# Will this change to a Trainium2 kernel pass its check?

The kernel runs 3 model parts in a row (bitnet, griffin, tinyllama) on the 8 cores of one Trainium2 chip. It is written with Tile and Bass and kept as a source tree under src/, which a build step joins into one file. The check builds it, runs it in the instruction-level simulator with the race detector on, and compares the outputs with a reference. The source before the change passes.

## The change

~~~diff
--- a/src/bitnet/plan.py
+++ b/src/bitnet/plan.py
@@ -1,6 +1,7 @@
 from src.bitnet.config import HIDDEN_TILES, OWN, OWN_HIDDEN, T, TILES
 from src.common.base import BF, F32, P
 from src.common.norms import rstd_plan
+from src.common.stream import weight_plan
 PLAN = [
     *[(f"b_x{t}", [P, 2560], BF, 0, 0) for t in range(3)],
     *[(f"b_junk{t}", [P, 2560], BF, 0, 0) for t in range(3)],
@@ -15,13 +16,14 @@
     ("b_scaled_sign", [P, 1], F32, 0, 1),
     ("b_hT", [P, TILES, T], BF, 0, 1),
     *[(f"b_{n}_{use}", [P, T], F32, 1, 1) for n in ("cos", "sin") for use in "qk"],
-    ("b_wkv", [P, 2, TILES, 80], BF, 0, 1),
-    ("b_wq", [P, TILES, OWN], BF, 0, 1),
-    ("b_wo", [P, TILES, OWN], BF, 0, 3),
-    ("b_wg", [P, TILES, OWN_HIDDEN], BF, 1, 4),
-    ("b_wu", [P, TILES, OWN_HIDDEN], BF, 1, 4),
-    ("b_wd", [P, HIDDEN_TILES, OWN], BF, 2, 5),
+    ("b_wkv_0", [P, 2, TILES, 80], BF, 0, 1),
+    *weight_plan("b_wq", TILES, OWN, 4, 0, 1),
+    *weight_plan("b_wo", TILES, OWN, 4, 0, 3),
+    *weight_plan("b_wg", TILES, OWN_HIDDEN, 4, 1, 4),
+    *weight_plan("b_wu", TILES, OWN_HIDDEN, 4, 1, 4),
+    *weight_plan("b_wd", HIDDEN_TILES, OWN, 3, 2, 5),
     ("b_xT", [P, 3, T], BF, 1, 3),
+    *[(f"b_kvT{i}", [P, T], BF, 1, 1) for i in range(2)],
     ("b_kv_mine", [P, 3, 160], BF, 1, 1),
     ("b_kv_raw", [P, 8, 480], BF, 1, 1),
     ("b_kv", [P, 3, 2, 640], BF, 1, 2),
@@ -45,8 +47,8 @@
     *[(f"b_hid_mine{i}", [P, T], BF, 4, 5) for i in range(4)],
     *[(f"b_hid{i}", [P, 8, T], BF, 4, 5) for i in range(4)],
     ("b_y", [P, 3, T], BF, 5, 8),
-    ("b_y_mine", [P, 3, OWN], BF, 6, 7),
-    ("b_y_all", [P, 3, 8, 256], BF, 7, 9),
-    ("b_y_shared", [P, 3, 8, 128], BF, 7, 9),
+    ("b_y_mine", [P, 3, OWN], BF, 6, 9),
+    ("b_y_all", [P, 3, 8, 256], BF, 8, 10),
+    ("b_y_shared", [P, 3, 8, 128], BF, 8, 10),
 ]
 
--- a/src/bitnet/qkv.py
+++ b/src/bitnet/qkv.py
@@ -4,17 +4,22 @@
 from src.common.rope import rotate
 from src.common.transpose import evacuate, transpose
 def keys_values(k, hT, weights):
-    banks = [k.arena.bank("kv") for _ in TOKENS]
+    banks, out = [k.arena.bank("kv") for _ in range(2)], []
     for j in range(TILES):
-        for (t0, n), ps in zip(TOKENS, banks):
-            out = ps[:n, 0 : 2 * KV_SHARE].rearrange("p (s c) -> p s c", s=2)
-            k.nc.tensor.matmul(out, hT[:, j, t0 : t0 + n], weights[:, :, j, :], start=j == 0, stop=j == TILES - 1)
-    return banks
-def send_keys_values(k, ex, banks, rstd, raw):
+        for s, ps in enumerate(banks):
+            k.nc.tensor.matmul(ps[:KV_SHARE, 0:T], weights.tiles[0][:, s, j, :], hT[:, j, :], start=j == 0, stop=j == TILES - 1)
+    for s, ps in enumerate(banks):
+        out.append(k.tile(f"b_kvT{s}"))
+        evacuate(k, out[s][:KV_SHARE, :], ps[:KV_SHARE, 0:T], engine=("act", "dve")[s])
+    return out
+def send_keys_values(k, ex, turned, rstd, raw):
     mine = k.tile("b_kv_mine")
     k.nc.gpsimd.memset(mine[64:128, 2, :], 0.0)
-    for t, (_, n) in enumerate(TOKENS):
-        evacuate(k, mine[:n, t, :], banks[t][:n, 0 : 2 * KV_SHARE], rstd[:n, t : t + 1], engine=("act", "dve", "act")[t])
+    for t, (t0, n) in enumerate(TOKENS):
+        ps = k.arena.half("kvt")
+        for s in range(2):
+            transpose(k, ps[:n, s * KV_SHARE : (s + 1) * KV_SHARE], turned[s][:KV_SHARE, t0 : t0 + n])
+        evacuate(k, mine[:n, t, :], ps[:n, 0 : 2 * KV_SHARE], rstd[:n, t : t + 1], engine=("act", "dve", "act")[t])
     ex.gather(raw[:], mine[:].rearrange("p t c -> p (t c)"))
 def order_keys_values(k, raw):
     out = k.tile("b_kv")
--- a/src/bitnet/weights.py
+++ b/src/bitnet/weights.py
@@ -1,29 +1,26 @@
 from src.bitnet.config import OWN, TILES
-from src.common.stream import column_parts
+from src.common.stream import by_rows
 TWO, SHARED = 256, 2048
-def keys_values(k, tile):
-    for s, name in enumerate(("bitnet_w_k", "bitnet_w_v")):
-        yield [(tile[:, s], k.ins[name].rearrange("(p k) c -> p k c", k=TILES))]
-def query_columns(k, tile):
-    w = k.ins["bitnet_w_q"].rearrange("(p k) c -> p k c", k=TILES)
-    for first in range(0, TILES, 5):
-        rows = slice(first, first + 5)
-        yield [(tile[:, rows, 0:TWO], w[:, rows, k.rank.own(TWO)]), (tile[:, rows, TWO:OWN], w[:, rows, k.rank.shared(128, SHARED)])]
-def model_columns(weight, parts):
-    def pieces(k, tile):
+def keys_values(k):
+    def pairs(tile):
+        names = ("bitnet_w_k", "bitnet_w_v")
+        return [(tile[:, s], k.ins[n].rearrange("(p k) c -> p k c", k=TILES)) for s, n in enumerate(names)]
+    return [pairs]
+def model_columns(weight, parts, **how):
+    def load(k):
         w = k.ins[weight]
-        return column_parts(tile, [(0, w[:, k.rank.own(TWO)]), (TWO, w[:, k.rank.shared(128, SHARED)])], parts)
-    return pieces
+        return by_rows([(0, w[:, k.rank.own(TWO)]), (TWO, w[:, k.rank.shared(128, SHARED)])], parts, **how)
+    return load
 def hidden_columns(weight, parts):
-    def pieces(k, tile):
+    def load(k):
         w = k.ins[weight]
         shared = w[:, k.rank.at(k.rank.pid * 3 // 8 * 128 + 3072, 128)]
-        return column_parts(tile, [(0, w[:, k.rank.own(OWN)]), (OWN, shared)], parts)
-    return pieces
+        return by_rows([(0, w[:, k.rank.own(OWN)]), (OWN, shared)], parts)
+    return load
 LOADS = [
     ("b_wkv", keys_values),
-    ("b_wq", query_columns),
-    ("b_wo", model_columns("bitnet_w_o", 2)),
+    ("b_wq", model_columns("bitnet_w_q", 4, pattern="(p k) c -> p k c", k=TILES)),
+    ("b_wo", model_columns("bitnet_w_o", 4)),
     ("b_wg", hidden_columns("bitnet_w_gate", 4)),
     ("b_wu", hidden_columns("bitnet_w_up", 4)),
     ("b_wd", model_columns("bitnet_w_down", 3)),
--- a/src/common/arena.py
+++ b/src/common/arena.py
@@ -28,6 +28,8 @@
         assert len(self.entries) == len(entries), "two entries of one name"
         self.top = place(list(self.entries.values()))
         self.count = 0
+    def born(self, name: str) -> int:
+        return self.entries[f"{name}_0"].born
     def tile(self, name: str):
         e = self.entries.pop(name)
         return self.sbuf.tile(e.shape, e.dtype, name=name, tag=name, offset=e.offset)
@@ -36,4 +38,6 @@
         return self.psum.tile([P, 512 if dtype == F32 else 1024], dtype, name=f"{name}_{self.count}", tag="bank")
     def half(self, name: str):
         return self.bank(name, BF)
+def usage(entries) -> list[int]:
+    return [sum(e.size for e in entries if e.born <= s <= e.dies) for s in range(14)]
 
--- a/src/common/linear.py
+++ b/src/common/linear.py
@@ -5,7 +5,7 @@
     def add(self, k, sources, last):
         for n, (tile, moving) in enumerate(sources):
             stop = last and n == len(sources) - 1
-            k.nc.tensor.matmul(self.view, self.weights[:, tile, self.columns], moving, start=not self.started, stop=stop, skip_group_check=self.shared)
+            k.nc.tensor.matmul(self.view, self.weights(tile, self.columns), moving, start=not self.started, stop=stop, skip_group_check=self.shared)
             self.started = True
 def project(k, view, weights, columns, sources):
     Output(view, weights, columns).add(k, sources, True)
--- a/src/common/stream.py
+++ b/src/common/stream.py
@@ -1,9 +1,20 @@
-RING = 24
+from src.common.base import BF, P
+RING = 40
+def weight_plan(name, tiles, columns, parts, born, dies):
+    return [(f"{name}_{i}", [P, n, columns], BF, born, dies) for i, (_, n) in enumerate(cut(tiles, parts))]
+def cut(tiles, parts):
+    step = -(-tiles // parts)
+    return [(first, min(step, tiles - first)) for first in range(0, tiles, step)]
+class Weight:
+    def __init__(self, tiles, step):
+        self.tiles, self.step = tiles, step
+    def __call__(self, tile, columns=slice(None)):
+        return self.tiles[tile // self.step][:, tile % self.step, columns]
 class Stream:
     def __init__(self, k, loads):
-        self.k, self.tiles, self.count = k, {}, 0
+        self.k, self.done, self.count = k, {}, 0
         self.sems = [k.tc.alloc_semaphore(f"stream{i}") for i in range(RING)]
-        self.loads = [(k.arena.entries[name].born, name, parts) for name, parts in loads]
+        self.loads = [(k.arena.born(name), name, parts) for name, parts in loads]
     def issue(self, tile, pairs):
         k, sem = self.k, self.sems[self.count % RING]
         self.count += 1
@@ -11,27 +22,26 @@
             for out, in_ in pairs:
                 k.nc.sync.dma_start(out=out, in_=in_).then_inc(sem, 16)
     def load(self, name, parts):
-        tile = self.tiles[name] = self.k.tile(name)
-        for pairs in parts(self.k, tile):
-            self.issue(tile, pairs)
-        return tile
+        makers = parts(self.k)
+        tiles = [self.k.tile(f"{name}_{i}") for i in range(len(makers))]
+        for tile, pairs in zip(tiles, makers):
+            self.issue(tile, pairs(tile))
+        self.done[name] = Weight(tiles, tiles[0].shape[1])
     def load_next(self, name):
         [(_, _, parts)] = [x for x in self.loads if x[1] == name]
         self.loads = [x for x in self.loads if x[1] != name]
-        return self.load(name, parts)
+        self.load(name, parts)
     def step(self, now: int):
         for born, name, parts in [x for x in self.loads if x[0] <= now]:
             self.load(name, parts)
         self.loads = [x for x in self.loads if x[0] > now]
     def __getitem__(self, name: str):
-        return self.tiles[name]
-def column_parts(tile, pieces, parts):
-    views = [(at, v.rearrange("(k p) c -> p k c", p=128), v.shape[1]) for at, v in pieces]
-    n = views[0][1].shape[1]
-    step = -(-n // parts)
-    for first in range(0, n, step):
-        rows = slice(first, min(n, first + step))
-        yield [(tile[:, rows, at : at + width], v[:, rows, :]) for at, v, width in views]
+        return self.done[name]
+def by_rows(pieces, parts, pattern="(k p) c -> p k c", **sizes):
+    views = [(at, v.rearrange(pattern, **(sizes or dict(p=P))), v.shape[1]) for at, v in pieces]
+    def part(first, n):
+        return lambda tile: [(tile[:, :, at : at + width], v[:, first : first + n, :]) for at, v, width in views]
+    return [part(first, n) for first, n in cut(views[0][1].shape[1], parts)]
 def sliced(weight, parts):
-    return lambda k, tile: column_parts(tile, [(0, k.ins[weight][:, :])], parts)
+    return lambda k: by_rows([(0, k.ins[weight][:, :])], parts)
 
--- a/src/griffin/plan.py
+++ b/src/griffin/plan.py
@@ -1,16 +1,17 @@
 from src.common.base import BF, F32, P
 from src.common.norms import rstd_plan
+from src.common.stream import weight_plan
 from src.griffin.config import OWN, OWN_HIDDEN, T
 TWO, FOUR = range(2), range(4)
 PLAN = [
-    ("g_wu", [P, 16, OWN], BF, 3, 6),
-    ("g_wy", [P, 16, OWN], BF, 3, 6),
-    ("g_wr", [P, 16, OWN], BF, 4, 7),
-    ("g_wi", [P, 16, OWN], BF, 4, 7),
-    ("g_wo", [P, 16, OWN], BF, 5, 8),
-    ("g_wg", [P, 16, OWN_HIDDEN], BF, 5, 9),
-    ("g_wup", [P, 16, OWN_HIDDEN], BF, 6, 9),
-    ("g_wd", [P, 32, OWN], BF, 6, 10),
+    *weight_plan("g_wu", 16, OWN, 2, 3, 6),
+    *weight_plan("g_wy", 16, OWN, 2, 3, 6),
+    *weight_plan("g_wr", 16, OWN, 2, 4, 7),
+    *weight_plan("g_wi", 16, OWN, 2, 4, 7),
+    *weight_plan("g_wo", 16, OWN, 2, 5, 8),
+    *weight_plan("g_wg", 16, OWN_HIDDEN, 4, 5, 9),
+    *weight_plan("g_wup", 16, OWN_HIDDEN, 4, 6, 9),
+    *weight_plan("g_wd", 32, OWN, 4, 6, 10),
     ("g_rate", [P, 2], F32, 3, 7),
     ("g_half_b", [P, 4], F32, 3, 7),
     *[(f"g_x_mine{i}", [P, T], BF, 5, 6) for i in TWO],
--- a/src/tinyllama/attend.py
+++ b/src/tinyllama/attend.py
@@ -1,5 +1,6 @@
 from src.common.base import AF, OP, P, X
 from src.common.transpose import evacuate, transpose
+from src.tinyllama.cache import values_of
 from src.tinyllama.config import GROUP_HEADS, HEAD, KEYS, MINE, PAIRS, PAST, ROW_TILES, TILES
 def place_queries(k, roped, blocks, kT):
     nc = k.nc
@@ -56,8 +57,7 @@
         columns = slice(16 * pair, 16 * pair + 16)
         both = slice(2 * pair, 2 * pair + 2)
         for j in range(TILES):
-            values = past[:, pair, j, :, :].rearrange("p b e -> p (b e)")
-            k.nc.tensor.matmul(ps[:, columns], values, pT[:, j, columns], start=j == 0, stop=False)
+            k.nc.tensor.matmul(ps[:, columns], values_of(past, pair, j), pT[:, j, columns], start=j == 0, stop=False)
         values = v_row[:, both, :].rearrange("o b e -> o (b e)")
         k.nc.tensor.matmul(ps[:, columns], values, new[:, columns], start=False, stop=True)
     out = k.tile("t_mix_mine")
--- a/src/tinyllama/cache.py
+++ b/src/tinyllama/cache.py
@@ -1,12 +1,14 @@
 from src.common.base import P
 from src.common.transpose import evacuate, transpose
 from src.tinyllama.config import PAIRS, PAST, TILES
+def values_of(past, pair, j):
+    return past.tiles[pair // 4][:, pair % 4, j, :, :].rearrange("p b e -> p (b e)")
 def turn_keys(k, past):
     out = k.tile("t_kT")
     for pair in range(PAIRS):
         ps = k.arena.half("kT")
         for j in range(TILES):
-            transpose(k, ps[:, j * P : (j + 1) * P], past[:, pair, j, :, :].rearrange("p b e -> p (b e)"))
+            transpose(k, ps[:, j * P : (j + 1) * P], values_of(past, pair, j))
         evacuate(k, out[:, pair, 0:PAST], ps[:, 0:PAST])
     return out
 def query_blocks(k):
--- a/src/tinyllama/plan.py
+++ b/src/tinyllama/plan.py
@@ -1,11 +1,12 @@
 from src.common.base import BF, F32, P
+from src.common.stream import weight_plan
 from src.tinyllama.config import KEYS, MINE, OWN, PAIRS, SEQUENCES, TILES
 PLAN = [
-    ("t_wq", [P, 16, 512], BF, 9, 11),
-    ("t_wkv", [P, 16, 128], BF, 9, 11),
-    ("t_wo", [P, 16, OWN], BF, 10, 13),
-    ("t_kp", [P, PAIRS, TILES, 2, 64], BF, 7, 10),
-    ("t_vp", [P, PAIRS, TILES, 2, 64], BF, 8, 12),
+    *weight_plan("t_wq", 16, 512, 2, 9, 11),
+    *weight_plan("t_wkv", 16, 128, 1, 9, 11),
+    *weight_plan("t_wo", 16, OWN, 1, 10, 13),
+    *[(f"t_kp_{i}", [P, 4, TILES, 2, 64], BF, 7, 10) for i in range(3)],
+    *[(f"t_vp_{i}", [P, 4, TILES, 2, 64], BF, 8, 12) for i in range(3)],
     ("t_kT", [P, PAIRS, KEYS], BF, 7, 12),
     ("t_angle_row", [1, 2, 64], BF, 0, 4),
     ("t_angle_bf", [MINE, 2, 64], F32, 4, 11),
--- a/src/tinyllama/qkv.py
+++ b/src/tinyllama/qkv.py
@@ -24,7 +24,7 @@
     psq, pskv = k.arena.bank("tq"), k.arena.bank("tkv")
     for out, w in ((psq[:MINE, 0:512], wq), (pskv[:MINE, 0:128], wkv)):
         for tile in range(16):
-            k.nc.tensor.matmul(out, x[:, tile // 2, tile % 2, :], w[:, tile, :], start=tile == 0, stop=tile == 15)
+            k.nc.tensor.matmul(out, x[:, tile // 2, tile % 2, :], w(tile), start=tile == 0, stop=tile == 15)
     return psq, pskv
 def scale_rows(k, psq, pskv, scale):
     nc, qk, v = k.nc, k.tile("t_qk"), k.tile("t_v_new")
--- a/src/tinyllama/weights.py
+++ b/src/tinyllama/weights.py
@@ -1,13 +1,16 @@
-from src.common.stream import column_parts, sliced
+from src.common.stream import by_rows, sliced
 from src.tinyllama.config import PAIRS
-def keys_values(k, tile):
-    return column_parts(tile, [(0, k.ins["tinyllama_w_k"][:, :]), (64, k.ins["tinyllama_w_v"][:, :])], 1)
+PAST_PARTS = 3
+def keys_values(k):
+    return by_rows([(0, k.ins["tinyllama_w_k"][:, :]), (64, k.ins["tinyllama_w_v"][:, :])], 1)
 def past(weight):
-    def parts(k, tile):
+    def load(k):
         view = k.ins[weight].rearrange("b o (p j) e -> p (b o) j e", j=5)
-        for first in range(0, 2 * PAIRS, 8):
-            yield [(tile[:, b // 2, :, b % 2, :], view[:, b]) for b in range(first, first + 8)]
-    return parts
+        pairs = PAIRS // PAST_PARTS
+        def part(first):
+            return lambda tile: [(tile[:, b // 2, :, b % 2, :], view[:, 2 * first + b]) for b in range(2 * pairs)]
+        return [part(first) for first in range(0, PAIRS, pairs)]
+    return load
 LOADS = [
     ("t_kp", past("tinyllama_k_past")),
     ("t_vp", past("tinyllama_v_past")),
--- a/src/tinyllama/wo.py
+++ b/src/tinyllama/wo.py
@@ -18,7 +18,7 @@
         for h in range(4):
             tile = 4 * head + h
             x = both[:, head, h].rearrange("p b s -> p (b s)")
-            nc.tensor.matmul(ps[:SEQUENCES, 0:OWN], x, weights[:, tile, :], start=tile == 0, stop=tile == 15)
+            nc.tensor.matmul(ps[:SEQUENCES, 0:OWN], x, weights(tile), start=tile == 0, stop=tile == 15)
     nc.vector.tensor_tensor(y[:], ps[:SEQUENCES, 0:OWN], residual[:], op=OP.add)
     every = k.tile("t_y_all")
     with exchange(k, [every]) as ex:
~~~

## Review

The change splits weight tiles into parts, raises RING to 40 and moves lifetimes in the bitnet plan. Which files make up src/, so that the users of these tiles can be followed?

~~~text
$ wc -l src/*
    1 src/NAME
   26 src/bitnet/angles.py
   52 src/bitnet/attend.py
   17 src/bitnet/config.py
   59 src/bitnet/embed.py
   44 src/bitnet/ffn.py
   51 src/bitnet/plan.py
   50 src/bitnet/qkv.py
   25 src/bitnet/result.py
   30 src/bitnet/weights.py
   14 src/bitnet/wo.py
  206 src/build.py
   38 src/common/arena.py
   14 src/common/base.py
   32 src/common/consts.py
   17 src/common/exchange.py
   22 src/common/handover.py
   19 src/common/kernel.py
   19 src/common/linear.py
   46 src/common/norms.py
   10 src/common/rope.py
    6 src/common/softmax.py
   36 src/common/stream.py
   16 src/common/transpose.py
   28 src/common/vectors.py
   37 src/griffin/branches.py
    8 src/griffin/config.py
   43 src/griffin/ffn.py
   38 src/griffin/gates.py
   45 src/griffin/plan.py
   20 src/griffin/result.py
   11 src/griffin/weights.py
   15 src/main.py
  160 src/schedule.py
   15 src/tinyllama/angles.py
   79 src/tinyllama/attend.py
   15 src/tinyllama/cache.py
   13 src/tinyllama/config.py
   35 src/tinyllama/plan.py
   44 src/tinyllama/qkv.py
   17 src/tinyllama/weights.py
   26 src/tinyllama/wo.py
 1499 total
~~~

The list shows 42 files, with src/schedule.py at 160 lines and src/common/arena.py at 38. How does src/common/arena.py place tiles by their born and dies steps, and how are the PSUM banks allotted?

~~~text
$ cat -n src/common/arena.py | sed -n '1,38p'
1	from src.common.base import BF, F32, P, size_of
2	LIMIT = 207 * 1024
3	class Entry:
4	    def __init__(self, name, shape, dtype, born, dies):
5	        self.name, self.shape, self.dtype, self.born, self.dies = name, list(shape), dtype, born, dies
6	        size = size_of(dtype)
7	        for n in shape[1:]:
8	            size *= n
9	        self.size = -(-size // 32) * 32
10	        self.offset = None
11	def place(entries: list[Entry], limit: int = LIMIT) -> int:
12	    top, done = 0, []
13	    for e in sorted(entries, key=lambda e: (-e.size, e.born, e.name)):
14	        spot = 0
15	        for other in sorted((o for o in done if o.born <= e.dies and e.born <= o.dies), key=lambda o: o.offset):
16	            if other.offset - spot >= e.size:
17	                break
18	            spot = max(spot, other.offset + other.size)
19	        e.offset = spot
20	        done.append(e)
21	        top = max(top, spot + e.size)
22	    assert top <= limit, f"SBUF plan needs {top} bytes a partition, {limit} are there"
23	    return top
24	class Arena:
25	    def __init__(self, sbuf, psum, entries: list[tuple]):
26	        self.sbuf, self.psum = sbuf, psum
27	        self.entries = {e[0]: Entry(*e) for e in entries}
28	        assert len(self.entries) == len(entries), "two entries of one name"
29	        self.top = place(list(self.entries.values()))
30	        self.count = 0
31	    def tile(self, name: str):
32	        e = self.entries.pop(name)
33	        return self.sbuf.tile(e.shape, e.dtype, name=name, tag=name, offset=e.offset)
34	    def bank(self, name: str, dtype=F32):
35	        self.count += 1
36	        return self.psum.tile([P, 512 if dtype == F32 else 1024], dtype, name=f"{name}_{self.count}", tag="bank")
37	    def half(self, name: str):
38	        return self.bank(name, BF)
~~~

The function place in arena.py lets two tiles share bytes when their born..dies ranges do not meet, and every PSUM tile uses the one tag "bank". At which real steps do lines 80 to 160 of src/schedule.py issue the loads and use b_y_mine, b_y_all and b_y_shared?

~~~text
$ cat -n src/schedule.py | sed -n '80,159p'
80	    chunks = [k.tile(f"b_mix{i}") for i in range(3)]
81	    with exchange(k, chunks) as ex:
82	        attend.attend(k, ex, chunks, queries, keys, every, pair)
83	    w.step(3)
84	    handover = HandOver(k, ("b_x1_mine", "b_sq", "b_x1g", "b_row", "b_rows"), 3)
85	    with exchange(k, handover.outs) as ex:
86	        x1 = wo.output_projection(k, ex, handover, chunks, w["b_wo"], xT)
87	    k.prepared = gates.prepare(k)
88	    w.step(4)
89	    k.tiny_tables = tangles.spread(k, k.tiny_row)
90	    hidden = [k.tile(f"b_hid{i}") for i in range(4)]
91	    with exchange(k, hidden) as ex:
92	        rstd = Rstd(k, "b_n2", handover.rows, BITNET_D, power=1)
93	        ffn.up(k, ex, hidden, handover.chunks, rstd, w["b_wg"], w["b_wu"])
94	    w.step(5)
95	    handover = HandOver(k, ("g_x_mine", "g_sq", "g_x", "g_row", "g_rows"), 2)
96	    with exchange(k, handover.outs) as ex:
97	        def done(i, y):
98	            if i < 2:
99	                handover.send(ex, i, y[:, i, 0:256], k.vectors("griffin_g_a", i), k.consts.ones[:])
100	            if i == 1:
101	                handover.send_squares(ex)
102	        y = ffn.down(k, hidden, w["b_wd"], x1, done)
103	    return y, handover
104	def griffin_layer(k, y0, handover):
105	    w = k.stream
106	    x = [y0[:, i, 0:256] for i in range(2)]
107	    w.step(6)
108	    gathered = [k.tile(f"g_u{i}") for i in range(2)]
109	    with exchange(k, gathered) as ex:
110	        rstd = Rstd(k, "g_n1", handover.rows, GRIFFIN_D)
111	        own_u, side = branches.branches(k, ex, gathered, handover.chunks, rstd, w["g_wu"], w["g_wy"])
112	    out0 = result.turn_output(k, y0)
113	    w.step(7)
114	    k.blocks = cache.query_blocks(k)
115	    z = [k.tile(f"g_z{i}") for i in range(2)]
116	    with exchange(k, z) as ex:
117	        gates.recurrence(k, ex, z, gathered, w["g_wr"], w["g_wi"], own_u, side, k.prepared, lambda i: None)
118	    w.step(8)
119	    handover = HandOver(k, ("g_x1_mine", "g_sq1_", "g_x1g", "g_row1", "g_rows1"), 2)
120	    with exchange(k, handover.outs) as ex:
121	        x1 = gffn.output_projection(k, ex, handover, z, w["g_wo"], x)
122	    out0 = result.send(k, out0)
123	    w.step(9)
124	    hidden = [k.tile(f"g_hid{i}") for i in range(4)]
125	    with exchange(k, hidden) as ex:
126	        rstd = Rstd(k, "g_n2", handover.rows, GRIFFIN_D)
127	        gffn.up(k, ex, hidden, handover.chunks, rstd, w["g_wg"], w["g_wup"])
128	    kT = cache.turn_keys(k, w["t_kp"])
129	    w.step(10)
130	    gathered = k.tile("t_x")
131	    with exchange(k, [gathered]) as ex:
132	        y = gffn.down(k, hidden, w["g_wd"], x1, lambda i, y: None)
133	        tqkv.send(k, ex, gathered, y)
134	    result.store(k, *out0)
135	    return y, kT, gathered
136	def tinyllama_layer(k, y1, gathered, kT):
137	    w = k.stream
138	    w.step(11)
139	    x = two.own_input(k, y1)
140	    half = tqkv.take_half(k, gathered)
141	    ps = tqkv.project(k, half, w["t_wq"], w["t_wkv"])
142	    qk, v = tqkv.scale_rows(k, *ps, tqkv.rstd(k, half))
143	    out1 = gresult.send(k, gresult.turn_output(k, y1))
144	    roped = tqkv.rotate(k, qk, k.tiny_tables)
145	    w.step(12)
146	    mixed = k.tile("t_mix")
147	    with exchange(k, [mixed]) as ex:
148	        tattend.attend(k, ex, mixed, roped, v, k.blocks, kT, w["t_vp"])
149	    gresult.store(k, out1)
150	    w.step(13)
151	    two.output_projection(k, mixed, w["t_wo"], x)
152	def run(tc, ins, outs):
153	    plan = [*consts.PLAN, *vectors.plan(29), *BITNET, *GRIFFIN, *TINYLLAMA]
154	    with tc.sbuf_pool(name="sbuf", bufs=1) as sbuf, tc.psum_pool(name="psum", bufs=8) as psum:
155	        k = Kernel(tc, ins, outs, Arena(sbuf, psum, plan))
156	        with tc.manual_schedule():
157	            k.stream = Stream(k, [*weights.LOADS, *gweights.LOADS, *tweights.LOADS])
158	            y0, handover = bitnet_layer(k)
159	            y1, kT, gathered = griffin_layer(k, y0, handover)
~~~

The diff shows only parts of src/common/stream.py and raises RING from 24 to 40. In which critical section does issue enclose the DMA starts?

~~~text
$ cat -n src/common/stream.py | sed -n '1,36p'
1	RING = 24
2	class Stream:
3	    def __init__(self, k, loads):
4	        self.k, self.tiles, self.count = k, {}, 0
5	        self.sems = [k.tc.alloc_semaphore(f"stream{i}") for i in range(RING)]
6	        self.loads = [(k.arena.entries[name].born, name, parts) for name, parts in loads]
7	    def issue(self, tile, pairs):
8	        k, sem = self.k, self.sems[self.count % RING]
9	        self.count += 1
10	        with k.tc.tile_critical(name=f"load{self.count}", done={(sem, 16 * len(pairs)): [tile[:]]}):
11	            for out, in_ in pairs:
12	                k.nc.sync.dma_start(out=out, in_=in_).then_inc(sem, 16)
13	    def load(self, name, parts):
14	        tile = self.tiles[name] = self.k.tile(name)
15	        for pairs in parts(self.k, tile):
16	            self.issue(tile, pairs)
17	        return tile
18	    def load_next(self, name):
19	        [(_, _, parts)] = [x for x in self.loads if x[1] == name]
20	        self.loads = [x for x in self.loads if x[1] != name]
21	        return self.load(name, parts)
22	    def step(self, now: int):
23	        for born, name, parts in [x for x in self.loads if x[0] <= now]:
24	            self.load(name, parts)
25	        self.loads = [x for x in self.loads if x[0] > now]
26	    def __getitem__(self, name: str):
27	        return self.tiles[name]
28	def column_parts(tile, pieces, parts):
29	    views = [(at, v.rearrange("(k p) c -> p k c", p=128), v.shape[1]) for at, v in pieces]
30	    n = views[0][1].shape[1]
31	    step = -(-n // parts)
32	    for first in range(0, n, step):
33	        rows = slice(first, min(n, first + step))
34	        yield [(tile[:, rows, at : at + width], v[:, rows, :]) for at, v, width in views]
35	def sliced(weight, parts):
36	    return lambda k, tile: column_parts(tile, [(0, k.ins[weight][:, :])], parts)
~~~

The lines show eight PSUM slots under tc.psum_pool, a one-slot SBUF pool with fixed offsets, and one tile_critical per DMA group with a done count on a ring of semaphores. The source lines printed so far do not show how Tile treats two tiles at one offset or a done count. Which pages in docs describe tile_critical, done, offset and manual_schedule?

~~~text
$ grep -rnE 'tile_critical|manual_schedule|done=|offset=|overlapp' docs
(library or docs, not printed)
~~~

The change alters Output.add to call weights as a function, and Stream.load to expect one plan tile per part. Which lines of src/ make parts, call project or Output, or take weights from the stream?

~~~text
$ grep -rnE 'project\(|Output\(|sliced\(|column_parts|hidden_columns|weights\[|RING|\bT, |TOKENS =|TILES =|TILES, |KV_SHARE|OWN =|OWN_HIDDEN =' src
src/griffin/gates.py:3:from src.griffin.config import T, chunk_sources
src/griffin/gates.py:26:    outputs = [Output(k.arena.bank("ri")[:, 0:T], w, slice(i * P, (i + 1) * P)) for i in range(2) for w in (wr, wi)]
src/griffin/config.py:4:OWN = 256
src/griffin/config.py:5:OWN_HIDDEN = 512
src/griffin/config.py:6:TOKENS = token_tiles(T)
src/griffin/plan.py:21:    *rstd_plan("g_n1", T, 6, 6),
src/griffin/plan.py:38:    *rstd_plan("g_n2", T, 9, 9),
src/griffin/weights.py:3:    ("g_wu", sliced("griffin_w_u", 2)),
src/griffin/weights.py:4:    ("g_wy", sliced("griffin_w_y", 2)),
src/griffin/weights.py:5:    ("g_wr", sliced("griffin_w_r", 2)),
src/griffin/weights.py:6:    ("g_wi", sliced("griffin_w_i", 2)),
src/griffin/weights.py:7:    ("g_wo", sliced("griffin_w_o", 2)),
src/griffin/weights.py:8:    ("g_wg", sliced("griffin_w_mgate", 4)),
src/griffin/weights.py:9:    ("g_wup", sliced("griffin_w_mup", 4)),
src/griffin/weights.py:10:    ("g_wd", sliced("griffin_w_mdown", 4)),
src/griffin/ffn.py:3:from src.griffin.config import T, chunk_sources
src/griffin/ffn.py:10:    outputs = [Output(k.arena.bank("go")[:, 0:T], weights, slice(i * P, (i + 1) * P)) for i in range(2)]
src/griffin/ffn.py:19:        outputs.append([Output(bank[:, n * T : (n + 1) * T], w, slice(i * P, (i + 1) * P), fresh=n == 0) for n, w in enumerate((wg, wup))])
src/griffin/ffn.py:41:    outputs = [Output(k.arena.bank("gd")[:, 0:T], weights, slice(i * P, (i + 1) * P)) for i in range(2)]
src/griffin/branches.py:3:from src.griffin.config import T, chunk_sources
src/griffin/branches.py:15:    outputs = [Output(k.arena.bank("uy")[:, 0:T], w, slice(i * P, (i + 1) * P)) for w in (wu, wy) for i in range(2)]
src/schedule.py:141:    ps = tqkv.project(k, half, w["t_wq"], w["t_wkv"])
src/common/stream.py:1:RING = 24
src/common/stream.py:5:        self.sems = [k.tc.alloc_semaphore(f"stream{i}") for i in range(RING)]
src/common/stream.py:8:        k, sem = self.k, self.sems[self.count % RING]
src/common/stream.py:28:def column_parts(tile, pieces, parts):
src/common/stream.py:35:def sliced(weight, parts):
src/common/stream.py:36:    return lambda k, tile: column_parts(tile, [(0, k.ins[weight][:, :])], parts)
src/common/linear.py:8:            k.nc.tensor.matmul(self.view, self.weights[:, tile, self.columns], moving, start=not self.started, stop=stop, skip_group_check=self.shared)
src/common/linear.py:10:def project(k, view, weights, columns, sources):
src/common/linear.py:11:    Output(view, weights, columns).add(k, sources, True)
src/common/exchange.py:4:GATHER_TOKENS = "R p t c -> S p t R c"
src/tinyllama/config.py:7:TILES = 5
src/tinyllama/config.py:10:OWN = 256
src/tinyllama/config.py:13:ROW_TILES = ((0, 8), (8, 4))
src/tinyllama/plan.py:7:    ("t_kp", [P, PAIRS, TILES, 2, 64], BF, 7, 10),
src/tinyllama/plan.py:8:    ("t_vp", [P, PAIRS, TILES, 2, 64], BF, 8, 12),
src/tinyllama/plan.py:27:    ("t_pT", [P, TILES, 192], BF, 12, 12),
src/tinyllama/weights.py:1:from src.common.stream import column_parts, sliced
src/tinyllama/weights.py:4:    return column_parts(tile, [(0, k.ins["tinyllama_w_k"][:, :]), (64, k.ins["tinyllama_w_v"][:, :])], 1)
(81 lines in all)
~~~

The docs grep pointed to docs/trainium-docs/programming-models/02-tile.md, lines 48 to 147, for offsets and critical sections. When do tiles that share bytes wait for each other?

~~~text
$ cat -n docs/trainium-docs/programming-models/02-tile.md | sed -n '46,100p'
(library or docs, not printed)
~~~

The same grep pointed to lines 118 to 184 of docs/trainium-docs/programming-models/02-tile.md. Does Tile order two sections that add to one semaphore, and what holds back an engine inside a manual schedule?

~~~text
$ cat -n docs/trainium-docs/programming-models/02-tile.md | sed -n '116,195p'
(library or docs, not printed)
~~~

The src grep showed 40 of 81 lines, without the bitnet users. Which constants does src/bitnet/config.py set, and which are the bitnet rows and token tiles?

~~~text
$ grep -rnE . src/bitnet/config.py
1:from src.common.base import token_tiles
2:T = 320
3:D = 2560
4:TILES = 20
5:HIDDEN_TILES = 27
6:KV_HEADS = 5
7:KV_SHARE = 80
8:SCALE = 0.088388348
9:TOKENS = token_tiles(T)
10:OWN = 384
11:OWN_HIDDEN = 512
12:def model_chunks(chunks):
13:    first = [[(2 * r + i, chunks[i][:, r, :]) for r in range(8)] for i in (0, 1)]
14:    return first + [[(16 + a, chunks[2][:, 2 * a, :]) for a in range(4)]]
15:def hidden_chunks(chunks):
16:    first = [[(3 * r + i, chunks[i][:, r, :]) for r in range(8)] for i in (0, 1, 2)]
17:    return first + [[(24 + a, chunks[3][:, 3 * a, :]) for a in range(3)]]
~~~

send_keys_values now transposes through src/common/transpose.py, whose lines have not been read. What are the operands and identity of transpose, and does evacuate take a None scale?

~~~text
$ grep -rnE . src/common/transpose.py
1:from src.common.base import AF, OP
2:def transpose(k, out, in_):
3:    n = in_.shape[0]
4:    k.nc.tensor.transpose(out, in_, k.consts.ident[:n, :n])
5:def evacuate(k, out, in_, scale=None, engine=None):
6:    k.turn += 1
7:    engine = engine or ("act", "dve")[k.turn % 2]
8:    if engine == "act":
9:        if scale is None:
10:            k.nc.scalar.activation(out, in_, AF.Copy)
11:        else:
12:            k.nc.scalar.activation(out, in_, AF.Copy, scale=scale)
13:    elif scale is None:
14:        k.nc.vector.tensor_copy(out, in_)
15:    else:
16:        k.nc.vector.tensor_scalar(out, in_, scale, None, op0=OP.mult)
~~~

The plan moves b_y_mine to 6..9 and b_y_all and b_y_shared to 8..10. Where in src/bitnet/result.py are these tiles allocated, written and read?

~~~text
$ grep -rnE . src/bitnet/result.py
1:from src.bitnet.config import OWN, TOKENS
2:from src.common.base import P
3:from src.common.exchange import GATHER_TOKENS, exchange
4:from src.common.transpose import evacuate, transpose
5:def turn_output(k, y):
6:    mine = k.tile("b_y_mine")
7:    k.nc.gpsimd.memset(mine[64:128, 2, :], 0.0)
8:    for t, (t0, n) in enumerate(TOKENS):
9:        ps = k.arena.half("y")
10:        for i in range(3):
11:            transpose(k, ps[:n, i * P : (i + 1) * P], y[:, i, t0 : t0 + n])
12:        evacuate(k, mine[:n, t, :], ps[:n, 0:OWN])
13:    return mine
14:def send(k, mine):
15:    every, shared = k.tile("b_y_all"), k.tile("b_y_shared")
16:    with exchange(k, [every, shared], stream="out") as ex:
17:        ex.gather(every[:], mine[:, :, 0:256], GATHER_TOKENS)
18:        ex.gather(shared[:], mine[:, :, 256:OWN], GATHER_TOKENS)
19:    return every, shared
20:def store(k, every, shared):
21:    out, issue = k.outs[0], k.nc.sync.dma_start
22:    for t, (t0, n) in enumerate(TOKENS):
23:        issue(out=out[t0 : t0 + n, 0:2048], in_=every[:n, t, :, :].rearrange("p r c -> p (r c)"))
24:        pairs = shared[:].rearrange("p t (a b) c -> p t a b c", b=2)
25:        issue(out=out[t0 : t0 + n, 2048:2560].rearrange("p (a c) -> p a c", a=4), in_=pairs[:n, t, :, 0, :])
~~~

The change relies on tinyllama PAIRS together with parts of four pairs. What values has src/tinyllama/config.py?

~~~text
$ grep -rnE . src/tinyllama/config.py
1:SEQUENCES = 48
2:MINE = 24
3:PAIRS = 12
4:GROUP_HEADS = 8
5:HEAD = 64
6:PAST = 640
7:TILES = 5
8:KEYS = PAST + 1
9:D = 2048
10:OWN = 256
11:SCALE = 0.125
12:FIRST = 208
13:ROW_TILES = ((0, 8), (8, 4))
~~~

Config gives 12 pairs, so three parts of four hold them. Unread are the semaphore total for RING 40 and lines 14 to 17 of src/tinyllama/weights.py, whose part counts must match the plan. What does the check say?

## Verdict

1. The change gives each weight part its own SBUF tile and done count, widens the ring to 40, computes keys and values transposed, and moves b_y lifetimes.
2. Memory: in step 9 the live entries include g_wg, g_wup, g_wd 49152, t_wq 16384, t_wkv 4096, t_kp and t_vp 30720, t_kT 15392 and b_y_all with b_y_shared 18432. Placing them by arena.py lines 13 to 21 leaves room below 211968, so no overflow is expected.
3. Shared bytes: for tiles placed with offset=, 02-tile.md line 48 makes the first write of a tile wait for the last use of those that were written before it on the same bytes. b_y_all and b_y_shared are allocated at schedule.py line 122 (step 8) and stored at line 134 (step 10), which the new 8 to 10 covers.
4. Ring: each section of stream.py lists its semaphore in done=. For such a semaphore 02-tile.md line 157 holds an increment back until the section before has its full count, increments from other cores excepted (line 174). The increments of stream.py come from this core's own DMAs, so no semaphore race is expected.
5. Keys and values: PE multiplies into two banks, ACT and DVE copy rows 0 to 79, PE transposes exactly those rows with ident[:80,:80]; five banks replace three of eight. No unwritten row is read.
6. Open: the semaphore supply, and the part counts of t_wq and t_wo in unread lines of src/tinyllama/weights.py; a mismatch would refuse the build. Weighed as unlikely.

Forecast: passes.

## The check

~~~text
tile_stack_bitnet_griffin_tinyllama.py: 40 modules, 1359 lines
Relative error of output 0 in the simulator: 5.557e-03
Relative error of output 1 in the simulator: 7.023e-03
Relative error of output 2 in the simulator: 7.019e-03
1 passed
~~~

## What the pass rests on

The check passed, so the two open points did not fire; the printed errors lie between 5.557e-03 and 7.023e-03. The kernel stores b_y_all at schedule.py line 134, after w.step(10) at line 129 loads t_wo. What does the check say if b_y_all is planned to die at 9 again, so that t_wo may take its bytes?

The last step 10 in the b_y_all entry of src/bitnet/plan.py keeps its bytes from tiles born at step 10. With 9, place in arena.py puts t_kT at 0 to 15392, b_y_all at 15392 to 27680 and t_wo_0, born at 10, at 15392 too. Stream.step(10) issues the t_wo load on sync at line 129, ahead of the store at line 134 on sync, which reads b_y_all. The load should wait for that store, and the manual order holds the store behind the load, so the scheduler should report a deadlock.

~~~diff
--- a/src/bitnet/plan.py
+++ b/src/bitnet/plan.py
@@ -48,7 +48,7 @@
     *[(f"b_hid{i}", [P, 8, T], BF, 4, 5) for i in range(4)],
     ("b_y", [P, 3, T], BF, 5, 8),
     ("b_y_mine", [P, 3, OWN], BF, 6, 9),
-    ("b_y_all", [P, 3, 8, 256], BF, 8, 10),
+    ("b_y_all", [P, 3, 8, 256], BF, 8, 9),
     ("b_y_shared", [P, 3, 8, 128], BF, 8, 10),
 ]
 
~~~

The build should stop with a deadlock from Tile's scheduler, likely naming t_wo_0 or its load as waiting for the bytes of b_y_all, before any core runs.

~~~text
tile_stack_bitnet_griffin_tinyllama.py: 40 modules, 1359 lines
E   concourse.bass_interp.DeadlockException: Deadlock detected!
E   Tile t_wo_0_2054 (needed by I-2728, InstRemoteWaitInc from src/common/stream.py:21) is waiting for a slot of tag 't_wo_0' (without tag= or offset=, a tile's tag is its name) of pool 'sbuf' (bufs=1); live tiles on the bytes of that tag's free slots: b_y_all_1752.
E   Tile t_x_2059 (needed by I-2060, InstRemoteDMABroadcastHostgenTriggerAnt from src/common/exchange.py:16) is waiting for a slot of tag 't_x' (without tag= or offset=, a tile's tag is its name) of pool 'sbuf' (bufs=1); live tiles on the bytes of that tag's free slots: b_y_all_1752.
E   If tiles on the same bytes must be live at the same time, give one of them other bytes, for example with offset= or a larger ring window.
Core 0 deadlocked waiting for tile slot t_wo_0_2054 (space=SB, bytes=1048576, tag=Some("t_wo_0_sbuf_95")) in I-2728
Core 0 deadlocked waiting for tile slot t_x_2059 (space=SB, bytes=393216, tag=Some("t_x_sbuf_95")) in I-2060
(cores stuck: [0]; every core's waits and its program are in check.log)
1 failed
~~~

## Why

In src/bitnet/plan.py the changed kernel plans b_y_all through step 10. In src/schedule.py, under tc.manual_schedule(), w.step(10) at line 129 writes the t_wo load on nc.sync ahead of the store of b_y_all at line 134, also on nc.sync. With only that end set back to 9, Tile's scheduler stopped the build: t_wo_0 and t_x each waited for a slot on bytes where b_y_all was still live. The run bears out the planned end; it does not separate t_wo_0 from t_x, and no run isolates the ring of 40, the part counts or the transposed keys and values. To carry away: an end of 9, before the store in step 10, passed in the source before the change, but failed here where b_y_all's bytes also went to t_wo_0, loaded ahead of that store on the same queue, and to t_x; an end of 10 passed.

Read before the verdict: src/common/arena.py:1-38, src/schedule.py:80-159, src/common/stream.py:1-36, docs/trainium-docs/programming-models/02-tile.md:46-100, docs/trainium-docs/programming-models/02-tile.md:116-195.
